# Will this change to a Trainium2 kernel pass its check?

The kernel runs 3 model parts in a row (vith, minicpm2, bitnet) on the 8 cores of one Trainium2 chip. It is written with Tile and Bass and kept as a source tree under src/, which a build step joins into one file. The check builds it, runs it in the instruction-level simulator with the race detector on, and compares the outputs with a reference. The source before the change passes.

## The change

~~~diff
--- a/src/common/exchange.py
+++ b/src/common/exchange.py
@@ -100,8 +100,6 @@
         start += n
         entry = rehearsal.sends[start - 1][1]
     return [k for k, _, _ in rehearsal.sends]
-def to_owners(out, src):
-    return Move(out, src, rearrange="R (S i) c f -> S (c i) R f")
 def partial(out, src):
     return Move(out, src, rearrange="R (S i) f -> S (R i) f")
 def rows_in_dram(out, src):
--- a/src/common/own.py
+++ b/src/common/own.py
@@ -1,21 +1,8 @@
 from src.common.env import BF16, F32, P
 from src.common.groups import OWN
-from src.common.weave import COLUMN, Pause, pe
+from src.common.weave import pe
 def block(ap, b, width):
     return ap[:, b * width : (b + 1) * width]
-def project_own(env, ring, own_t, w, kn, half, width):
-    out = []
-    for b in range(half // width):
-        ps = env.arena.bank(ring, [P, width])
-        for k in range(kn):
-            for g in range(2):
-                c0 = g * half + b * width
-                env.nc.tensor.matmul(ps[64 * g : 64 * g + 64, :], lhsT=own_t[:, k, :], rhs=w[:, k, c0 : c0 + width], start=k == 0, stop=k == kn - 1)
-            if k % 4 == 3:
-                yield pe(width, 4)
-        out.append(ps)
-        yield Pause(cost=(kn % 4) * width * COLUMN)
-    return out
 def sum_own(env, ring, parts, group, half, width):
     out = []
     for b in range(half // width):
@@ -39,9 +26,4 @@
     return column.unsqueeze(len(shape) - 1).to_broadcast(shape)
 def folds(column):
     return column.rearrange("p (g b) -> p g b", g=2)
-def turn_mix(env, ring, got, kd):
-    ps = env.arena.bank(ring, [P, kd, 64], BF16)
-    for k in range(kd):
-        env.nc.tensor.transpose(ps[:, k, :], got[:, k * P : (k + 1) * P], env.consts.ident[0:64, 0:64])
-    return ps
 
--- /dev/null
+++ b/src/common/partials.py
@@ -0,0 +1,15 @@
+from src.common.env import P
+from src.common.exchange import partial
+from src.common.mm import accumulate, over
+def project(env, name, group, ring, port, side, w, kn, width, block=512):
+    parts = []
+    for c in range(group.n):
+        part = env.arena.tile(f"{name}_part{group.name}", [P, width], slots=group.n)
+        for n0 in range(0, width, block):
+            n1 = min(n0 + block, width)
+            ps = env.arena.bank(ring, [P, n1 - n0])
+            yield from accumulate(env, ps[:], over(kn, lambda j: side(j, c), lambda j: w(j, n0, n1)), n1 - n0)
+            env.copy(part[:, n0:n1], ps[:])
+        parts.append(part)
+    port.send([partial(g[:], p[:]) for g, p in zip(port.tiles, parts)])
+
--- a/src/minicpm2/attn.py
+++ b/src/minicpm2/attn.py
@@ -1,7 +1,7 @@
 from src.common.attend import attend
-from src.common.env import P
-from src.common.own import turn_mix
-from src.minicpm2.config import DH, KD, MY_Q
+from src.common.env import BF16, P
+from src.common.weave import Pause
+from src.minicpm2.config import DH, MY_Q
 PLACES = ((0, 0), (0, 64), (1, 0))
 def mix_of(env, group, rings, qkv):
     nc = env.nc
@@ -18,9 +18,14 @@
             units.append((scores, m + 1, lambda c: v[:, c, :], lambda i=i, h=h: mix[:, i, h * DH : (h + 1) * DH]))
     yield from attend(env, f"m{group.name}", rings, units, DH)
     return mix
-def own_mix(env, ring, got):
-    ps = turn_mix(env, ring, got[:].rearrange("p r f -> p (r f)"), KD)
-    mixT = env.arena.tile("m_mixT", [P, KD, 64], slots=2)
-    env.copy(mixT[:], ps[:])
+def turn_mix(env, group, rings, mix):
+    mixT = env.arena.tile(f"m_mixT{group.name}", [P, 2, group.width])
+    env.nc.vector.memset(mixT[64:128, 1, :], 0.0)
+    for j, n in enumerate((P, DH)):
+        ps = env.arena.bank(rings["t"], [n, group.width], BF16)
+        for c in range(group.n):
+            env.nc.tensor.transpose(ps[:, c * P : (c + 1) * P], mix[:, c, j * P : j * P + n], env.consts.ident[:])
+        env.copy(mixT[0:n, j, :], ps[:])
+    yield Pause(cost=0.1 + 0.1 * group.n, wait=0.5)
     return mixT
 
--- a/src/minicpm2/chain.py
+++ b/src/minicpm2/chain.py
@@ -1,8 +1,9 @@
-from src.common.exchange import Landing, to_owners
+from src.common.exchange import Landing
+from src.common.partials import project
 from src.common.weave import need, wait
 from src.minicpm2 import attn, entry, ffn, oproj, qkv
-from src.minicpm2.config import D, DH, KD, MY_Q
-LAG = {"input": {"A": 8.0, "B": 11.0}, "mix": {"0": 4.5, "1": 8.0}, "gather": {"0": 6.0, "1": 12.0}, "sum": {"0": 7.0, "1": 12.0}}
+from src.minicpm2.config import D, KD, KH
+LAG = {"input": {"A": 8.0, "B": 11.0}, "gather": {"0": 6.0, "1": 12.0}, "sum": {"0": 7.0, "1": 12.0}}
 def inputs(env, s, source, rings):
     y0, own = s.y0[source.name], 16 * source.n
     port = env.ports.open(f"m_in{source.name}", [Landing(f"m_hT{source.name}", [128, 8, KD * own])])
@@ -14,19 +15,21 @@
     env.done(f"qkv{source.name}")
 def rest(env, s, g, rings):
     t, own = s.tiles, 16 * g.n
-    port = env.ports.open(f"m_mix{g.name}", [Landing(f"m_gotmix{g.name}", [64, 8, MY_Q * DH], zero=True, view=lambda ap: ap[g.own, :, :])])
-    mix = yield from attn.mix_of(env, g, rings, s.mqkv)
-    port.send([to_owners(port.tile[g.own, :, :], mix[:])])
-    yield wait(LAG["mix"][g.name])
+    mixT = yield from attn.turn_mix(env, g, rings, (yield from attn.mix_of(env, g, rings, s.mqkv)))
+    yield need("m_wo")
+    got = env.ports.open(f"m_o{g.name}", [Landing(f"m_goto{g.name}{c}", [128, D]) for c in range(g.n)])
+    wo = t["m_wo"]
+    yield from project(env, "m_o", g, rings["mm"], got, lambda j, c: mixT[:, j, c * 128 : (c + 1) * 128], lambda j, n0, n1: wo[:, j, n0:n1], 2, D)
+    yield wait(LAG["sum"][g.name])
     ah = env.ports.open(f"m_h{g.name}", [Landing(f"m_h2T{g.name}", [128, 8, KD * own])])
-    yield need("m_wo")
-    x1 = yield from oproj.project_and_norm(env, g, rings, ah, attn.own_mix(env, rings["t"], port.tile), t["m_wo"], s.mx[int(g.name)], s.cols["m"]["g_m"])
+    x1 = yield from oproj.sum_and_norm(env, g, rings, ah, got.tiles, s.mx[int(g.name)], s.cols["m"]["g_m"])
     env.done(f"m_o{g.name}")
     yield wait(LAG["gather"][g.name])
     yield need("m_wup")
     hid = yield from ffn.hidden(env, g, rings["mm"], ah.tile, t["m_wgate"], t["m_wup"])
     got = env.ports.open(f"m_part{g.name}", [Landing(f"m_got{g.name}{c}", [128, D]) for c in range(g.n)])
-    yield from ffn.down(env, g, rings["mm"], got, hid, t["m_wdown"])
+    wd = t["m_wdown"]
+    yield from project(env, "m_d", g, rings["mm"], got, lambda j, c: hid[:, j, c * 128 : (c + 1) * 128], lambda j, n0, n1: wd[:, j, n0:n1], KH, D)
     env.done(f"m_part{g.name}")
     yield wait(LAG["sum"][g.name])
     s.y1[g.name] = yield from ffn.finish(env, g, rings["mm"], got.tiles, x1)
--- a/src/minicpm2/config.py
+++ b/src/minicpm2/config.py
@@ -11,6 +11,6 @@
 EIGHT = ("core_a", "core_b", "hbm")
 SHARDS = {
     "minicpm2_w_q": (None, EIGHT), "minicpm2_w_k": (None, EIGHT), "minicpm2_w_v": (None, EIGHT),
-    "minicpm2_w_gate": (None, EIGHT), "minicpm2_w_up": (None, EIGHT), "minicpm2_w_down": (EIGHT, None),
+    "minicpm2_w_o": (EIGHT, None), "minicpm2_w_gate": (None, EIGHT), "minicpm2_w_up": (None, EIGHT), "minicpm2_w_down": (EIGHT, None),
 }
 
--- a/src/minicpm2/ffn.py
+++ b/src/minicpm2/ffn.py
@@ -1,8 +1,7 @@
 from src.common.env import ACT, ALU, F32, P
-from src.common.exchange import partial
 from src.common.mm import accumulate, over
 from src.common.own import block, sum_own
-from src.minicpm2.config import BLOCK, D, DEPTH, HALF, HM, KD, KH
+from src.minicpm2.config import BLOCK, DEPTH, HALF, HM, KD, KH
 def hidden(env, group, ring, hT, wgate, wup):
     nc, tile, n = env.nc, env.arena.tile, group.width
     env.act_table("silu")
@@ -19,16 +18,6 @@
         yield from accumulate(env, up[:], over(KD, lambda k: wup[:, k, cols], lambda k: four[:, :, k, :]), n)
         nc.vector.tensor_tensor(group.in_order(hid[:, j, :]), group.gathered(act[:]), group.gathered(up[:]), ALU.mult)
     return hid
-def down(env, group, ring, port, hid, wdown):
-    nc, parts = env.nc, []
-    for c in range(group.n):
-        part = env.arena.tile(f"m_part{group.name}", [P, D], slots=group.n)
-        for n0 in range(0, D, 512):
-            ps = env.arena.bank(ring, [P, 512])
-            yield from accumulate(env, ps[:], over(KH, lambda j: hid[:, j, c * P : (c + 1) * P], lambda j: wdown[:, j, n0 : n0 + 512]), 512)
-            env.copy(part[:, n0 : n0 + 512], ps[:])
-        parts.append(part)
-    port.send([partial(g[:], p[:]) for g, p in zip(port.tiles, parts)])
 def finish(env, group, ring, gots, x1):
     y = env.arena.tile(f"m_y{group.name}", [P, HALF])
     for b, ps in enumerate((yield from sum_own(env, ring, gots, group, HALF, BLOCK))):
--- a/src/minicpm2/loads.py
+++ b/src/minicpm2/loads.py
@@ -6,10 +6,11 @@
     s.add("m_wqkv", [P, KD, 384], lambda t: [
         (t[:, :, c0:c1], ins[f"minicpm2_w_{n}"].rearrange("(k p) n -> p k n", p=P))
         for n, c0, c1 in (("q", 0, 192), ("k", 192, 256), ("k", 256, 320), ("v", 320, 384))])
-    s.add("m_wo", [P, KD, D], lambda t: columns(t, ins["minicpm2_w_o"].rearrange("(k p) n -> p k n", p=P), 12))
+    wo = ins["minicpm2_w_o"]
+    s.add("m_wo", [P, 2, D], lambda t: columns(t[:, 0, :], wo[0:128, :], 3) + columns(t[0:64, 1, :], wo[128:192, :], 3))
     for n in ("gate", "up"):
-        s.add(f"m_w{n}", [P, KD, MY_HID], lambda t, n=n: columns(t, ins[f"minicpm2_w_{n}"].rearrange("(k p) n -> p k n", p=P), 4))
-    s.add("m_wdown", [HM, KH, D], lambda t: columns(t, ins["minicpm2_w_down"].rearrange("(k p) n -> p k n", p=HM), 12))
+        s.add(f"m_w{n}", [P, KD, MY_HID], lambda t, n=n: columns(t, ins[f"minicpm2_w_{n}"].rearrange("(k p) n -> p k n", p=P), 2))
+    s.add("m_wdown", [HM, KH, D], lambda t: columns(t, ins["minicpm2_w_down"].rearrange("(k p) n -> p k n", p=HM), 6))
 def vectors(env, vecs):
     return dict(g_a=vecs.add(env.ins["minicpm2_g_a"][:]), g_m=vecs.add(env.ins["minicpm2_g_m"][:]))
 
--- a/src/minicpm2/oproj.py
+++ b/src/minicpm2/oproj.py
@@ -1,14 +1,14 @@
 from src.common.env import ALU, F32, P
 from src.common.norms import combine, inv_sqrt, square_sum
-from src.common.own import block, folds, project_own, turn_own, turned, wide
+from src.common.own import block, folds, sum_own, turn_own, turned, wide
 from src.common.weave import wait
 from src.minicpm2.config import BLOCK, D, DEPTH, HALF, KD
-def project_and_norm(env, group, rings, port, mixT, wo, x, gain):
+def sum_and_norm(env, group, rings, port, gots, x, gain):
     nc, tile = env.nc, env.arena.tile
     own = 16 * group.n
     x1, h, junk = tile(f"m_r{group.name}", [P, HALF], F32), tile("m_h2", [P, HALF], slots=2), tile("m_junk", [P, HALF], slots=2)
     stats = []
-    for b, ps in enumerate((yield from project_own(env, rings["mm"], mixT, wo, KD, HALF, BLOCK))):
+    for b, ps in enumerate((yield from sum_own(env, rings["mm"], gots, group, HALF, BLOCK))):
         st, xb = env.arena.small(), block(x1, b, BLOCK)
         nc.vector.scalar_tensor_tensor(xb, ps[:], DEPTH, block(x, b, BLOCK), ALU.mult, ALU.add)
         square_sum(env, xb, st[:], block(junk, b, BLOCK))
--- a/src/schedule.py
+++ b/src/schedule.py
@@ -14,7 +14,7 @@
 from src.common.rope import swap_matrix, table, table_load
 from src.common.stream import Stream
 from src.common.vectors import Vectors
-from src.common.weave import need, pe, weave
+from src.common.weave import need, pe, wait, weave
 from src.minicpm2 import chain as m_chain
 from src.minicpm2 import entry as m_entry
 from src.minicpm2 import loads as m_loads
@@ -30,7 +30,7 @@
     "warm": [0, 1],
 }
 X = {"mm": "x.mm", "s": "x.s", "t": "x.t"}
-SHOW = False
+SHOW = True
 SECTIONS = [4, 4, 4, 4, 4, 4]
 Y = {"mm": "y.mm", "s": "y.s", "t": "y.t"}
 def emit(tc, ins, outs):
@@ -65,7 +65,7 @@
     s.vecs[1].load()
     loads(env, s, ["v_rows", "v_wo"])
     table_inputs(env, s)
-    loads(env, s, ["v_wup", "v_wdown", "m_wqkv"])
+    loads(env, s, ["v_wup", "v_wdown"])
     env.ports = Ports(env, SECTIONS, env.arena.rehearsal)
     weave(env, [("loads", bulk(env, s)), ("a", express(env, s)), ("b", back(env, s)), ("out", outputs(env, s)), ("cache", cache(env, s))])
 def table_inputs(env, s):
@@ -79,17 +79,18 @@
     s.mqkv = m_qkv.homes(env)
     yield pe(128, 8)
 def bulk(env, s):
+    yield need("v_qkv")
+    loads(env, s, ["m_wqkv", "m_wo"])
+    env.nc.vector.memset(s.tiles["m_wo"][64:128, 1, :], 0.0)
     yield need("v_attnA")
-    loads(env, s, ["m_wo"])
-    yield need("v_oB")
-    loads(env, s, ["m_wgate", "m_wup", "m_wdown", "b_v"])
+    loads(env, s, ["m_wgate", "m_wup", "m_wdown"])
+    yield need("v_oA")
+    loads(env, s, ["b_v", "b_wqkv"])
     yield need("v_downB")
-    loads(env, s, ["b_wqkv", "b_wo"])
+    loads(env, s, ["b_wo", "b_wgate", "b_wup"])
     yield need("m_part0")
     s.qblk = b_attn.home(env)
     env.done("b_qblk")
-    yield need("m_o1")
-    loads(env, s, ["b_wgate", "b_wup"])
     yield need("b_attn")
     loads(env, s, ["b_wd"])
 def express(env, s):
@@ -122,6 +123,7 @@
     nat = [env.stream.load(f"b_kn{i}") for i in range(4)]
     for i in range(12):
         yield need(f"b_kn{i}")
+        yield wait(6.0)
         yield b_cache.turn(env, "z", s.kT, nat[i], i)
         if i < 8:
             nat.append(env.stream.load(f"b_kn{i + 4}"))
--- a/src/vith/attn.py
+++ b/src/vith/attn.py
@@ -1,7 +1,7 @@
 from src.common.attend import attend
-from src.common.env import ALU, P
-from src.common.own import turn_mix, wide
-from src.vith.config import DH, KD, MY_HEADS
+from src.common.env import ACT, BF16, P
+from src.common.weave import Pause
+from src.vith.config import DH, MY_HEADS
 def mix_of(env, group, rings, qkv):
     qT, kT, v = qkv
     mix = env.arena.tile("v_mix", [P, group.n, MY_HEADS * DH], slots=2)
@@ -13,9 +13,13 @@
             units.append((scores, 4, lambda c, h=h: v[:, c, h * DH : (h + 1) * DH], lambda j=j, h=h: mix[:, j, h * DH : (h + 1) * DH]))
     yield from attend(env, f"v{group.name}", rings, units, DH)
     return mix
-def own_mix(env, ring, got, bv):
-    ps = turn_mix(env, ring, got[:].rearrange("p r f -> p (r f)"), KD)
-    mixT = env.arena.tile("v_mixT", [P, KD, 64], slots=2)
-    env.nc.vector.tensor_tensor(mixT[:], ps[:], wide(bv, [P, KD, 64]), ALU.add)
+def turn_mix(env, group, rings, mix, bv):
+    mixT = env.arena.tile(f"v_mixT{group.name}", [DH, MY_HEADS, group.width])
+    for h in range(MY_HEADS):
+        ps = env.arena.bank(rings["t"], [DH, group.width], BF16)
+        for c in range(group.n):
+            env.nc.tensor.transpose(ps[:, c * P : (c + 1) * P], mix[:, c, h * DH : (h + 1) * DH], env.consts.ident[:])
+        env.nc.scalar.activation(mixT[:, h, :], ps[:], ACT.Identity, bias=bv[0:DH, h : h + 1])
+    yield Pause(cost=0.3, wait=0.5)
     return mixT
 
--- a/src/vith/chain.py
+++ b/src/vith/chain.py
@@ -1,9 +1,10 @@
 from src.common.env import ALU, F32
-from src.common.exchange import Landing, to_owners
-from src.common.weave import Pause, wait
+from src.common.exchange import Landing
+from src.common.partials import project
+from src.common.weave import Pause, need, wait
 from src.vith import attn, ffn, ln_in, oproj, qkv
-from src.vith.config import D, DH, GROUPS, KD, MY_HEADS, SCALE
-LAG = {"mix": {"A": 5.0, "B": 8.0}, "gather": {"A": 8.0, "B": 10.0}, "sum": {"A": 9.0, "B": 11.0}}
+from src.vith.config import D, GROUPS, KD, KH, MY_HEADS, SCALE
+LAG = {"gather": {"A": 8.0, "B": 10.0}, "sum": {"A": 9.0, "B": 11.0}}
 def prologue(env, s):
     t, cols = s.tiles, s.cols["v"]
     out, hTs, hs = qkv.homes(env), [env.arena.tile("v_hT", [128, KD, g.width], slots=2) for g in GROUPS], []
@@ -28,19 +29,22 @@
     env.done("v_qkv")
 def chain(env, s, g, rings):
     t, cols, own = s.tiles, s.cols["v"], 16 * g.n
-    am = env.ports.open(f"v_mix{g.name}", [Landing(f"v_gotmix{g.name}", [64, 8, MY_HEADS * DH], zero=True, view=lambda ap: ap[g.own, :, :])])
     mix = yield from attn.mix_of(env, g, rings, s.vqkv)
-    am.send([to_owners(am.tile[g.own, :, :], mix[:])])
     env.done(f"v_attn{g.name}")
-    yield wait(LAG["mix"][g.name])
+    mixT = yield from attn.turn_mix(env, g, rings, mix, cols["bv"])
+    yield need("v_wo")
+    got = env.ports.open(f"v_o{g.name}", [Landing(f"v_goto{g.name}{c}", [128, D]) for c in range(g.n)])
+    wo = t["v_wo"]
+    yield from project(env, "v_o", g, rings["mm"], got, lambda h, c: mixT[:, h, c * 128 : (c + 1) * 128], lambda h, n0, n1: wo[:, h, n0:n1], MY_HEADS, D)
+    yield wait(LAG["sum"][g.name])
     ah = env.ports.open(f"v_h{g.name}", [Landing(f"v_h2T{g.name}", [128, 8, KD * own])])
-    mixT = attn.own_mix(env, rings["t"], am.tile, cols["bv"])
-    base2 = yield from oproj.project_and_norm(env, g, rings, ah, mixT, t["v_wo"], s.base, t["v_rows"][:, 1, :], cols)
+    base2 = yield from oproj.sum_and_norm(env, g, rings, ah, got.tiles, s.base, t["v_rows"][:, 1, :], cols)
     env.done(f"v_o{g.name}")
     yield wait(LAG["gather"][g.name])
     hid = yield from ffn.up(env, g, rings["mm"], ah.tile, t["v_wup"], cols["bup"])
     got = env.ports.open(f"v_part{g.name}", [Landing(f"v_got{g.name}{c}", [128, D]) for c in range(g.n)])
-    yield from ffn.down(env, g, rings["mm"], got, hid, t["v_wdown"])
+    wd = t["v_wdown"]
+    yield from project(env, "v_d", g, rings["mm"], got, lambda j, c: hid[:, j, c * 128 : (c + 1) * 128], lambda j, n0, n1: wd[:, j, n0:n1], KH, D)
     env.done(f"v_down{g.name}")
     yield wait(LAG["sum"][g.name])
     s.y0[g.name] = yield from ffn.finish(env, g, rings["mm"], got.tiles, base2)
--- a/src/vith/config.py
+++ b/src/vith/config.py
@@ -12,7 +12,7 @@
 SHARDS = {
     "vith_w_q": (None, EIGHT), "vith_b_q": (EIGHT,),
     "vith_w_k": (None, EIGHT), "vith_b_k": (EIGHT,),
-    "vith_w_v": (None, EIGHT),
+    "vith_w_v": (None, EIGHT), "vith_b_v": (EIGHT,), "vith_w_o": (EIGHT, None),
     "vith_w_up": (None, EIGHT), "vith_b_up": (EIGHT,),
     "vith_w_down": (EIGHT, None),
 }
--- a/src/vith/ffn.py
+++ b/src/vith/ffn.py
@@ -1,8 +1,7 @@
 from src.common.env import ACT, ALU, P
-from src.common.exchange import partial
 from src.common.mm import accumulate, over
 from src.common.own import block, sum_own
-from src.vith.config import BLOCK, D, HALF, KD, KH
+from src.vith.config import BLOCK, HALF, KD, KH
 def up(env, group, ring, hT, wup, bup):
     env.act_table("gelu")
     hid, own = env.arena.tile("v_hid", [P, KH, group.width], slots=2), 16 * group.n
@@ -13,16 +12,6 @@
         env.act_table("gelu")
         env.nc.scalar.activation(group.in_order(hid[:, j, :]), group.gathered(ps[:]), ACT.Gelu_apprx_tanh, bias=bup[:, j : j + 1])
     return hid
-def down(env, group, ring, port, hid, wdown):
-    nc, parts = env.nc, []
-    for c in range(group.n):
-        part = env.arena.tile("v_part", [P, D], slots=4)
-        for n0, n1 in ((0, 512), (512, 1024), (1024, 1280)):
-            ps = env.arena.bank(ring, [P, n1 - n0])
-            yield from accumulate(env, ps[:], over(KH, lambda j: hid[:, j, c * P : (c + 1) * P], lambda j: wdown[:, j, n0:n1]), n1 - n0)
-            env.copy(part[:, n0:n1], ps[:])
-        parts.append(part)
-    port.send([partial(g[:], p[:]) for g, p in zip(port.tiles, parts)])
 def finish(env, group, ring, gots, base):
     y = env.arena.tile("v_y0", [P, HALF], slots=2)
     for b, ps in enumerate((yield from sum_own(env, ring, gots, group, HALF, BLOCK))):
--- a/src/vith/loads.py
+++ b/src/vith/loads.py
@@ -1,16 +1,16 @@
 from concourse import bass
 from src.common.env import P
 from src.common.stream import columns
-from src.vith.config import D, DH, HALF, KD, KH
+from src.vith.config import D, DH, HALF, KD, KH, MY_HEADS
 def add(env):
     ins, s = env.ins, env.stream
     for m in range(4):
         s.add(f"v_x{m}", [P, D], lambda t, m=m: [(t[:], ins["vith_x"][m * P : (m + 1) * P, :])], item="v_x", slots=4)
     for n in ("q", "k", "v"):
         s.add(f"v_w{n}", [P, KD, 160], lambda t, n=n: [(t[:], ins[f"vith_w_{n}"].rearrange("(k p) n -> p k n", p=P))])
-    s.add("v_wo", [P, KD, D], lambda t: columns(t, ins["vith_w_o"].rearrange("(k p) n -> p k n", p=P), 10))
-    s.add("v_wup", [P, KD, 640], lambda t: columns(t, ins["vith_w_up"].rearrange("(k p) n -> p k n", p=P), 5))
-    s.add("v_wdown", [P, KH, D], lambda t: columns(t, ins["vith_w_down"].rearrange("(k p) n -> p k n", p=P), 10))
+    s.add("v_wo", [DH, MY_HEADS, D], lambda t: columns(t, ins["vith_w_o"].rearrange("(h p) n -> p h n", p=DH), 5))
+    s.add("v_wup", [P, KD, 640], lambda t: columns(t, ins["vith_w_up"].rearrange("(k p) n -> p k n", p=P), 2))
+    s.add("v_wdown", [P, KH, D], lambda t: columns(t, ins["vith_w_down"].rearrange("(k p) n -> p k n", p=P), 5))
     s.add("v_rows", [P, 2, HALF], lambda t: [
         (t[64 * g : 64 * g + 64, i, :], ins[f"vith_b_{n}"][g * HALF : (g + 1) * HALF].partition_broadcast(64))
         for i, n in enumerate(("o", "down")) for g in range(2)])
@@ -29,6 +29,6 @@
 def vectors(env, vecs):
     ins = env.ins
     g_m, b_m = vecs.add(ins["vith_g_m"][:]), vecs.add(ins["vith_b_m"][:])
-    bv, bup = vecs.add(ins["vith_b_v"][:]), vecs.add(ins["vith_b_up"][:])
+    bv, bup = vecs.add(ins["vith_b_v"][:], DH), vecs.add(ins["vith_b_up"][:])
     return dict(g_m=g_m, b_m=b_m, bv=bv, bup=bup)
 
--- a/src/vith/oproj.py
+++ b/src/vith/oproj.py
@@ -1,18 +1,18 @@
 from src.common.env import ALU, F32, P
 from src.common.norms import combine, ln_scale, square_sum
-from src.common.own import block, folds, project_own, turn_own, turned, wide
+from src.common.own import block, folds, sum_own, turn_own, turned, wide
 from src.common.weave import wait
 from src.vith.config import BLOCK, D, HALF, KD
 def residual(env, x_own, b_o):
     base = env.arena.tile("v_base", [P, HALF], F32)
     env.nc.vector.tensor_tensor(base[:], x_own[:], b_o, ALU.add)
     return base
-def project_and_norm(env, group, rings, port, mixT, wo, base, b_down, cols):
+def sum_and_norm(env, group, rings, port, gots, base, b_down, cols):
     nc, tile = env.nc, env.arena.tile
     own = 16 * group.n
     x1, h, junk = tile("v_x1", [P, HALF], F32, slots=2), tile("v_h2", [P, HALF], slots=2), tile("v_junk", [P, HALF], slots=2)
     stats = []
-    for b, ps in enumerate((yield from project_own(env, rings["mm"], mixT, wo, KD, HALF, BLOCK))):
+    for b, ps in enumerate((yield from sum_own(env, rings["mm"], gots, group, HALF, BLOCK))):
         st, xb = env.arena.small(2), block(x1, b, BLOCK)
         nc.vector.scalar_tensor_tensor(xb, ps[:], 1.0, block(base, b, BLOCK), ALU.mult, ALU.add, accum_out=st[:, 0:1])
         square_sum(env, xb, st[:, 1:2], block(junk, b, BLOCK))
~~~

## Review

The diff gives vecs.add a second argument, DH, for vith_b_v in src/vith/loads.py, and the bias bv[0:DH, h : h + 1] is now read by an activation in src/vith/attn.py. The name vecs comes from Vectors, imported in src/schedule.py. Which statements of src/schedule.py create, load and turn these vectors?

~~~text
$ cat -n src/schedule.py | sed -n '20,99p'
20	from src.minicpm2 import loads as m_loads
21	from src.minicpm2 import qkv as m_qkv
22	from src.minicpm2.config import G0, G1
23	from src.vith import chain as v_chain
24	from src.vith import loads as v_loads
25	from src.vith.config import A, B
26	from src.vith.config import HALF as V_HALF
27	BANKS = {
28	    "x.mm": [0, 1], "x.s": [2], "x.t": [3], "y.mm": [4, 5], "y.s": [6], "y.t": [7],
29	    "xy.mm": [0, 1, 4, 5], "xy.s": [2, 6], "xy.t": [3, 7], "z": [6],
30	    "warm": [0, 1],
31	}
32	X = {"mm": "x.mm", "s": "x.s", "t": "x.t"}
33	SHOW = False
34	SECTIONS = [4, 4, 4, 4, 4, 4]
35	Y = {"mm": "y.mm", "s": "y.s", "t": "y.t"}
36	def emit(tc, ins, outs):
37	    ghost, rehearsal = Ghost(), Rehearsal()
38	    program(Env(ghost, ghost, ins, outs, Arena(BANKS, rehearsal), 0))
39	    sends = plan_sections(rehearsal, SECTIONS)
40	    if SHOW:
41	        print("MODEL", [(k, round(t, 1)) for k, (t, _), _ in rehearsal.sends], {k: round(v, 1) for k, v in rehearsal.events.items()})
42	        print("IDLE", round(sum(i[1] for i in rehearsal.idle), 1), [(round(t, 1), round(d, 1), who) for t, d, who in rehearsal.idle if d > 1.5])
43	    with tc.sbuf_pool(name="arena", bufs=1) as sbuf, tc.psum_pool(name="banks", bufs=1) as psum:
44	        pid = tc.nc.gpsimd.partition_id()
45	        with tc.manual_schedule():
46	            program(Env(tc, tc.nc, ins, outs, Arena(BANKS, rehearsal, sbuf, psum, sends), pid))
47	def loads(env, s, names):
48	    for name in names:
49	        s.tiles[name] = env.stream.load(name)
50	def program(env):
51	    s = SimpleNamespace(tiles={}, y0={}, y1={})
52	    env.stream = Stream(env)
53	    v_loads.add(env)
54	    m_loads.add(env)
55	    b_loads.add(env)
56	    env.consts = Consts(env)
57	    s.vecs = (Vectors(env, "early", env.nc.scalar), Vectors(env, "late", env.nc.sync))
58	    s.cols = {"v": v_loads.early_vectors(env, s.vecs[0])}
59	    s.vecs[0].load()
60	    env.consts.more(env)
61	    loads(env, s, ["v_x0", "v_wk", "v_x1", "v_wq", "v_x2", "v_wv", "v_x3"])
62	    s.tiles["v_xown"] = v_loads.own_rows(env)
63	    s.cols["v"].update(v_loads.vectors(env, s.vecs[1]))
64	    s.cols.update(m=m_loads.vectors(env, s.vecs[1]), b=b_loads.vectors(env, s.vecs[1]))
65	    s.vecs[1].load()
66	    loads(env, s, ["v_rows", "v_wo"])
67	    table_inputs(env, s)
68	    loads(env, s, ["v_wup", "v_wdown", "m_wqkv"])
69	    env.ports = Ports(env, SECTIONS, env.arena.rehearsal)
70	    weave(env, [("loads", bulk(env, s)), ("a", express(env, s)), ("b", back(env, s)), ("out", outputs(env, s)), ("cache", cache(env, s))])
71	def table_inputs(env, s):
72	    s.nat = {n: table_load(env, env.ins[f"minicpm2_{n}"], 512, 32) for n in ("cos", "sin")}
73	    s.cs = b_rope.load(env)
74	def tables(env, s):
75	    s.vecs[1].turn()
76	    s.rope = (table(env, "x.t", "m_cos", s.nat["cos"], 512, 32), table(env, "x.t", "m_sin", s.nat["sin"], 512, 32), swap_matrix(env, "swap32", 32))
77	    s.rot = b_rope.rotation(env, s.cs)
78	    s.mx = m_entry.homes(env)
79	    s.mqkv = m_qkv.homes(env)
80	    yield pe(128, 8)
81	def bulk(env, s):
82	    yield need("v_attnA")
83	    loads(env, s, ["m_wo"])
84	    yield need("v_oB")
85	    loads(env, s, ["m_wgate", "m_wup", "m_wdown", "b_v"])
86	    yield need("v_downB")
87	    loads(env, s, ["b_wqkv", "b_wo"])
88	    yield need("m_part0")
89	    s.qblk = b_attn.home(env)
90	    env.done("b_qblk")
91	    yield need("m_o1")
92	    loads(env, s, ["b_wgate", "b_wup"])
93	    yield need("b_attn")
94	    loads(env, s, ["b_wd"])
95	def express(env, s):
96	    yield from v_chain.prologue(env, s)
97	    yield from v_chain.chain(env, s, A, X)
98	    yield from m_chain.inputs(env, s, A, X)
99	    yield from m_chain.rest(env, s, G0, X)
~~~

Lines 57 to 65 put the vectors of v_loads.vectors, bv among them, in the late set, loaded on nc.sync; line 75 turns that set inside tables, which the lines shown do not call. Hazard: the earlier bias read in turn_mix may precede the turn. Where in src/schedule.py is tables called, and what must be done before it?

~~~text
$ cat -n src/schedule.py | sed -n '95,150p'
95	def express(env, s):
96	    yield from v_chain.prologue(env, s)
97	    yield from v_chain.chain(env, s, A, X)
98	    yield from m_chain.inputs(env, s, A, X)
99	    yield from m_chain.rest(env, s, G0, X)
100	    yield from b_chain.chain(env, s, X)
101	def back(env, s):
102	    yield need("v_qkv")
103	    yield from v_chain.chain(env, s, B, Y)
104	    yield from m_chain.inputs(env, s, B, Y)
105	    yield need("qkvA")
106	    yield from m_chain.rest(env, s, G1, Y)
107	def outputs(env, s):
108	    yield need("v_attnA")
109	    yield from tables(env, s)
110	    for event, name, y, g, out, half, again in (
111	        ("b_in", "y10", s.y1, G0, env.outs[1], 768, 1024), ("b_new", "y0A", s.y0, A, env.outs[0], V_HALF, 0),
112	        ("y0B", "y0B", s.y0, B, env.outs[0], V_HALF, 0), ("y11", "y11", s.y1, G1, env.outs[1], 768, 0)):
113	        yield need(event)
114	        rows = yield from gather_rows(env, f"rows_{name}", y[g.name], g, half, again)
115	        if again:
116	            s.x2 = b_entry.residual(env, rows)
117	            env.done("x2")
118	        store_rows(env, rows, out, g, half)
119	def cache(env, s):
120	    yield need("v_oB")
121	    s.kT = b_cache.home(env)
122	    nat = [env.stream.load(f"b_kn{i}") for i in range(4)]
123	    for i in range(12):
124	        yield need(f"b_kn{i}")
125	        yield b_cache.turn(env, "z", s.kT, nat[i], i)
126	        if i < 8:
127	            nat.append(env.stream.load(f"b_kn{i + 4}"))
128	    env.done("b_kT")
~~~

Lines 57 to 65 of src/schedule.py showed the late set holding bv, and line 75 its turn inside tables. The diff calls vecs.add with a second argument, DH. What does Vectors in src/common/vectors.py do in add, load and turn, and does add accept a chunk width and return columns that exist only after turn?

~~~text
$ cat -n src/common/vectors.py | sed -n '1,60p'
1	from src.common.env import BF16, F32, P
2	class Vectors:
3	    def __init__(self, env, name, queue):
4	        self.env, self.queue = env, queue
5	        self.rows = env.arena.tile(f"{name}_rows", [P, P])
6	        self.cols = env.arena.tile(f"{name}_cols", [P, P], F32)
7	        self.moves = []
8	        self.used = 0
9	    def add(self, vec, width=P):
10	        n = vec.shape[0] // width
11	        first, self.used = self.used, self.used + n
12	        assert self.used <= P
13	        self.moves.append((self.rows[first : first + n, 0:width], vec.rearrange("(k w) -> k w", w=width)))
14	        return self.cols[:, first : first + n]
15	    def add_at(self, row, col, vec):
16	        self.moves.append((self.rows[row : row + 1, col : col + vec.shape[0]], vec.rearrange("(k w) -> k w", k=1)))
17	    def load(self):
18	        self.env.nc.vector.memset(self.rows[:], 0.0)
19	        for out, src in self.moves:
20	            self.queue.dma_start(out=out, in_=src)
21	    def turn(self):
22	        env, nc = self.env, self.env.nc
23	        ps = env.arena.bank("x.t", [P, P], BF16)
24	        nc.tensor.transpose(ps[:], self.rows[:], env.consts.ident[:])
25	        nc.vector.tensor_copy(self.cols[:], ps[:])
~~~

Line 9 accepts a width; lines 21 to 25 write the late columns in turn alone, and lines 107 to 109 of src/schedule.py run it after v_attnA. In the diff chain A marks v_attnA done, then runs turn_mix, whose first yield follows its activations. How do need and Pause in the weave module from the diff order those two strands?

~~~text
$ cat -n src/common/weave.py | sed -n '1,80p'
1	from dataclasses import dataclass
2	COLUMN = 0.52e-3
3	FLOOR = 0.06
4	IDLE = 1.5
5	@dataclass
6	class Pause:
7	    cost: float = 0.0
8	    wait: float = 0.0
9	    need: str = None
10	    vec: float = 0.0
11	    heavy: bool = False
12	    bulk: bool = False
13	def pe(columns, count=1, bulk=False):
14	    return Pause(cost=max(columns * COLUMN, FLOOR) * count, bulk=bulk)
15	def wait(us):
16	    return Pause(wait=us)
17	def need(event):
18	    return Pause(need=event)
19	def weave(env, streams):
20	    now, vector = env.now, 0.0
21	    left = {n: [g, now, None, False, False] for n, g in streams}
22	    while left:
23	        starts = {}
24	        for n, one in left.items():
25	            if one[2] in env.events:
26	                one[1], one[2] = max(one[1], env.events[one[2]]), None
27	            if one[2] is None:
28	                starts[n] = max(one[1], vector) if one[3] else one[1]
29	        assert starts, f"streams wait for { {n: one[2] for n, one in left.items()} }"
30	        name = min((n for n in starts if starts[n] <= now), key=lambda n: left[n][4], default=None)
31	        if name is None:
32	            name = min(starts, key=starts.get)
33	            if env.arena.rehearsal:
34	                env.arena.rehearsal.idle.append((now, starts[name] - now, {n: round(starts[n] - now, 1) if n in starts else one[2] for n, one in left.items()}))
35	            if starts[name] - now > IDLE:
36	                env.warm(starts[name] - now)
37	            now = starts[name]
38	        env.tick(now)
39	        try:
40	            p = next(left[name][0])
41	        except StopIteration:
42	            del left[name]
43	            continue
44	        vector = max(vector, now) + p.vec
45	        now += p.cost
46	        left[name][1:] = [now + p.wait, p.need, p.heavy, p.bulk]
47	    return now
~~~

Lines 21 to 25 of src/common/vectors.py write the columns in turn, and line 75 of src/schedule.py is one caller. Is there another caller of turn, or another use of vecs, tables or v_attnA in src/, that could write the late columns before the activation that the diff adds in chain A?

~~~text
$ grep -rnE '\.turn\(|vecs\[|tables\(|v_attn|_cols"|def done|\.done\(' src
src/minicpm2/chain.py:14:    env.done(f"qkv{source.name}")
src/minicpm2/chain.py:24:    env.done(f"m_o{g.name}")
src/minicpm2/chain.py:30:    env.done(f"m_part{g.name}")
src/minicpm2/chain.py:33:    env.done(f"y1{g.name}")
src/schedule.py:58:    s.cols = {"v": v_loads.early_vectors(env, s.vecs[0])}
src/schedule.py:59:    s.vecs[0].load()
src/schedule.py:63:    s.cols["v"].update(v_loads.vectors(env, s.vecs[1]))
src/schedule.py:64:    s.cols.update(m=m_loads.vectors(env, s.vecs[1]), b=b_loads.vectors(env, s.vecs[1]))
src/schedule.py:65:    s.vecs[1].load()
src/schedule.py:74:def tables(env, s):
src/schedule.py:75:    s.vecs[1].turn()
src/schedule.py:82:    yield need("v_attnA")
src/schedule.py:90:    env.done("b_qblk")
src/schedule.py:108:    yield need("v_attnA")
src/schedule.py:109:    yield from tables(env, s)
src/schedule.py:117:            env.done("x2")
src/schedule.py:125:        yield b_cache.turn(env, "z", s.kT, nat[i], i)
src/schedule.py:128:    env.done("b_kT")
src/common/stream.py:37:            env.done(name, self.free + LATENCY)
src/common/vectors.py:6:        self.cols = env.arena.tile(f"{name}_cols", [P, P], F32)
src/common/env.py:42:    def done(self, event, at=0.0):
src/vith/chain.py:13:            s.vecs[0].turn()
src/vith/chain.py:17:    ln_in.turn(env, hs[0:2], hTs[0], cols["g_a"], cols["b_a"])
src/vith/chain.py:22:    ln_in.turn(env, hs[2:4], hTs[1], cols["g_a"], cols["b_a"])
src/vith/chain.py:28:    env.done("v_qkv")
src/vith/chain.py:34:    env.done(f"v_attn{g.name}")
src/vith/chain.py:39:    env.done(f"v_o{g.name}")
src/vith/chain.py:44:    env.done(f"v_down{g.name}")
src/vith/chain.py:47:    env.done(f"y0{g.name}")
src/bitnet/chain.py:9:    env.done("b_in")
src/bitnet/chain.py:14:    env.done("b_new")
src/bitnet/chain.py:17:    pr, raw = yield from attn.turn(env, rings, new.tiles, s.rot, s.kT)
src/bitnet/chain.py:22:    env.done("b_attn")
~~~

The vectors file showed that the late columns are written by turn alone, from line 25. The diff edits chain in src/vith/chain.py but leaves the body of prologue, which express runs first at line 96 of src/schedule.py. Does prologue turn any set of vectors, and what does chain read before its first wait?

~~~text
$ cat -n src/vith/chain.py | sed -n '1,50p'
1	from src.common.env import ALU, F32
2	from src.common.exchange import Landing, to_owners
3	from src.common.weave import Pause, wait
4	from src.vith import attn, ffn, ln_in, oproj, qkv
5	from src.vith.config import D, DH, GROUPS, KD, MY_HEADS, SCALE
6	LAG = {"mix": {"A": 5.0, "B": 8.0}, "gather": {"A": 8.0, "B": 10.0}, "sum": {"A": 9.0, "B": 11.0}}
7	def prologue(env, s):
8	    t, cols = s.tiles, s.cols["v"]
9	    out, hTs, hs = qkv.homes(env), [env.arena.tile("v_hT", [128, KD, g.width], slots=2) for g in GROUPS], []
10	    for m in range(2):
11	        hs.append(ln_in.norm(env, t[f"v_x{m}"]))
12	        if m == 0:
13	            s.vecs[0].turn()
14	            cols["bq_s"] = env.arena.tile("v_bqs", [128, MY_HEADS], F32)
15	            env.nc.vector.tensor_scalar(cols["bq_s"][:], cols["bq"], SCALE, None, ALU.mult)
16	    env.warm(6.0)
17	    ln_in.turn(env, hs[0:2], hTs[0], cols["g_a"], cols["b_a"])
18	    for m in range(2, 4):
19	        hs.append(ln_in.norm(env, t[f"v_x{m}"]))
20	    yield Pause(cost=12.0)
21	    yield from qkv.project_qk(env, GROUPS[0], hTs[0], t["v_wq"], t["v_wk"], cols, out)
22	    ln_in.turn(env, hs[2:4], hTs[1], cols["g_a"], cols["b_a"])
23	    yield from qkv.project_v(env, GROUPS[0], hTs[0], t["v_wv"], out)
24	    yield from qkv.project_qk(env, GROUPS[1], hTs[1], t["v_wq"], t["v_wk"], cols, out)
25	    yield from qkv.project_v(env, GROUPS[1], hTs[1], t["v_wv"], out)
26	    s.base = oproj.residual(env, t["v_xown"], t["v_rows"][:, 0, :])
27	    s.vqkv = out
28	    env.done("v_qkv")
29	def chain(env, s, g, rings):
30	    t, cols, own = s.tiles, s.cols["v"], 16 * g.n
31	    am = env.ports.open(f"v_mix{g.name}", [Landing(f"v_gotmix{g.name}", [64, 8, MY_HEADS * DH], zero=True, view=lambda ap: ap[g.own, :, :])])
32	    mix = yield from attn.mix_of(env, g, rings, s.vqkv)
33	    am.send([to_owners(am.tile[g.own, :, :], mix[:])])
34	    env.done(f"v_attn{g.name}")
35	    yield wait(LAG["mix"][g.name])
36	    ah = env.ports.open(f"v_h{g.name}", [Landing(f"v_h2T{g.name}", [128, 8, KD * own])])
37	    mixT = attn.own_mix(env, rings["t"], am.tile, cols["bv"])
38	    base2 = yield from oproj.project_and_norm(env, g, rings, ah, mixT, t["v_wo"], s.base, t["v_rows"][:, 1, :], cols)
39	    env.done(f"v_o{g.name}")
40	    yield wait(LAG["gather"][g.name])
41	    hid = yield from ffn.up(env, g, rings["mm"], ah.tile, t["v_wup"], cols["bup"])
42	    got = env.ports.open(f"v_part{g.name}", [Landing(f"v_got{g.name}{c}", [128, D]) for c in range(g.n)])
43	    yield from ffn.down(env, g, rings["mm"], got, hid, t["v_wdown"])
44	    env.done(f"v_down{g.name}")
45	    yield wait(LAG["sum"][g.name])
46	    s.y0[g.name] = yield from ffn.finish(env, g, rings["mm"], got.tiles, base2)
47	    env.done(f"y0{g.name}")
~~~

The grep showed two turns of vectors: src/vith/chain.py:13 for the early set and src/schedule.py:75 for the late one. Weave runs a strand up to its next yield, so the chain A activations precede the late turn. Other hazards: SBUF space for the new tiles, need on v_wo. Where are arena tiles and banks defined and placed?

~~~text
$ grep -rnE 'class |def (tile|bank|small|copy|act_table|done|tick|warm|place|open)\b|raise|assert' src/common
src/common/arena.py:20:def place(notes, tries=400):
src/common/arena.py:33:    raise AssertionError(f"arena: no room for {key} ({size} bytes, {first}..{last}): {crowd(items, first, last)}")
src/common/arena.py:51:class Arena:
src/common/arena.py:58:    def tile(self, name, shape, dtype=BF16, slots=1):
src/common/arena.py:63:    def small(self, width=1, dtype=F32):
src/common/arena.py:65:    def bank(self, ring, shape, dtype=F32):
src/common/groups.py:4:class Group:
src/common/stream.py:10:class Stream:
src/common/weave.py:6:class Pause:
src/common/weave.py:29:        assert starts, f"streams wait for { {n: one[2] for n, one in left.items()} }"
src/common/rehearsal.py:1:class Ghost:
src/common/rehearsal.py:11:            raise AttributeError(name)
src/common/rehearsal.py:20:class Rehearsal:
src/common/rehearsal.py:27:    def tile(self, name, shape, dtype, slots):
src/common/consts.py:5:class Consts:
src/common/vectors.py:2:class Vectors:
src/common/vectors.py:12:        assert self.used <= P
src/common/env.py:11:class Env:
src/common/env.py:21:    def act_table(self, name):
src/common/env.py:25:    def copy(self, out, in_, engine=None):
src/common/env.py:32:    def tick(self, now):
src/common/env.py:36:    def warm(self, idle):
src/common/env.py:42:    def done(self, event, at=0.0):
src/common/exchange.py:8:class Landing:
src/common/exchange.py:26:class Move:
src/common/exchange.py:33:class Port:
src/common/exchange.py:40:    def tile(self):
src/common/exchange.py:47:class Ports:
src/common/exchange.py:54:    def open(self, key, landings):
src/common/exchange.py:85:        assert self.order[self.sent - 1] == port.key, (self.order[self.sent - 1], port.key)
src/common/exchange.py:94:    assert sum(sizes) == len(rehearsal.sends), f"{len(rehearsal.sends)} sends: {[k for k, _, _ in rehearsal.sends]}"
~~~

The grep pointed to src/common/arena.py for tile and place, where line 33 raises when a tile finds no room, and to src/common/rehearsal.py for the first pass. How are offsets set from lifetimes, so that late_cols may share bytes before its turn?

~~~text
$ cat -n src/common/arena.py | sed -n '1,80p'
1	from random import Random
2	from concourse import mybir
3	from src.common.env import BF16, F32
4	from src.common.rehearsal import Ghost
5	CAPACITY = 212800
6	ALIGN = 32
7	BANK = 2048
8	def size_of(note):
9	    n = mybir.dt.size(note["dtype"])
10	    for d in note["shape"][1:]:
11	        n *= d
12	    return -(-n // ALIGN) * ALIGN
13	def items_of(notes):
14	    items = {}
15	    for n in notes:
16	        key, size = (n["name"], n["slot"]), size_of(n)
17	        old = items.get(key, (0, n["first"], n["last"]))
18	        items[key] = (max(size, old[0]), min(n["first"], old[1]), max(n["last"], old[2]))
19	    return [(k, *v) for k, v in items.items()]
20	def place(notes, tries=400):
21	    items = items_of(notes)
22	    span = max(i[3] for i in items)[0]
23	    best = None
24	    for n in range(tries):
25	        rng = Random(n)
26	        life, noise = (n % 8) / 4, 0.0 if n < 8 else 0.6
27	        weight = lambda i: i[1] * (1 + life * (i[3][0] - i[2][0]) / span) * (1 + noise * rng.random())
28	        offsets, failed = place_in_order(sorted(items, key=lambda i: (-weight(i), i[0])))
29	        if not failed:
30	            return offsets
31	        best = failed if best is None or failed[1] < best[1] else best
32	    key, size, first, last = best
33	    raise AssertionError(f"arena: no room for {key} ({size} bytes, {first}..{last}): {crowd(items, first, last)}")
34	def place_in_order(items):
35	    done, offsets = [], {}
36	    for key, size, first, last in items:
37	        at = 0
38	        for start, end, f, l in sorted(done):
39	            if f <= last and first <= l and start < at + size and at < end:
40	                at = end
41	        if at + size > CAPACITY:
42	            return None, (key, size, first, last)
43	        done.append((at, at + size, first, last))
44	        offsets[key] = at
45	    return offsets, None
46	def crowd(items, first, last):
47	    moments = sorted({i[2] for i in items if first <= i[2] <= last} | {first})
48	    total, when = max((sum(i[1] for i in items if i[2] <= t <= i[3]), t) for t in moments)
49	    alive = sorted(((i[1], i[0][0]) for i in items if i[2] <= when <= i[3]), reverse=True)
50	    return f"{total} bytes at {when}: {alive[:24]}"
51	class Arena:
52	    def __init__(self, rings, rehearsal, sbuf=None, psum=None, sends=()):
53	        self.rings, self.sbuf, self.psum = rings, sbuf, psum
54	        self.rehearsal = None if sbuf else rehearsal
55	        self.offsets = place(rehearsal.tiles) if sbuf else None
56	        self.sends, self.landings = sends, rehearsal.landings
57	        self.turns = {}
58	    def tile(self, name, shape, dtype=BF16, slots=1):
59	        if self.rehearsal:
60	            return self.rehearsal.tile(name, shape, dtype, slots)
61	        turn = self.turns[name] = self.turns.get(name, -1) + 1
62	        return self.sbuf.tile(shape, dtype, name=name, tag=f"{name}_{turn}", offset=self.offsets[name, turn % slots])
63	    def small(self, width=1, dtype=F32):
64	        return self.tile("small", [128, width], dtype, slots=48)
65	    def bank(self, ring, shape, dtype=F32):
66	        if self.rehearsal:
67	            return Ghost(None, list(shape))
68	        turn = self.turns[ring] = self.turns.get(ring, -1) + 1
69	        bank = self.rings[ring][turn % len(self.rings[ring])]
70	        return self.psum.tile(shape, dtype, name=f"ps_{ring}", tag=f"ps_{ring}_{turn}", offset=bank * BANK)
~~~

Arena lines 44 and 62 give each tile one fixed offset from rehearsed lifetimes; the ordering of a read against a write lies in the libraries and those lines did not show it. The activation of chain A reads late_cols before turn writes it. What do the libraries do with a read of a tile that no earlier instruction wrote?

~~~text
$ grep -rnE '[Uu]ninit|[Uu]nwritten|never written|not written|before (it is |being |any |they are )?writ|without (a |any )?(prior )?writ|read.before.write|no writer|no producer' lib/concourse
(library or docs, not printed)
~~~

That grep gave lib/concourse/bass_interp_rust.pyi:453-465: the simulator checks reads by default and raises on bytes unwritten or belonging to another tensor. Whether the build refuses such a read earlier was not shown. Do the pages on Tile and Bass say what the build does when a tile is read before any write?

~~~text
$ grep -rnE '[Uu]ninit|[Uu]nwritten|never (been )?written|not (yet )?written|before (it|its|any|the|a) .{0,25}(write|written|writer)|no (earlier )?(write|writer|producer)|read first' docs
(library or docs, not printed)
~~~

The docs grep, at docs/trainium-docs/memories/02-psum.md:169 and the vector engine page, showed no build rule for a tile read before any write. The build could still refuse in Tile's own checks. Which lines in the libraries say that a tile read depends on an earlier writer, or raise where it has none?

~~~text
$ grep -rnE '(no|without|missing|lacks).{0,20}(prior|earlier|previous|preceding) (write|writer|def)|(read|reads|reading) .{0,40}(never|nothing|no one|not).{0,15}(wrote|written|write)|before (its|any|a|the) (first )?write|(first|next) (access|use).{0,30}(is a )?read|has no writ|no write' lib/concourse
(library or docs, not printed)
~~~

That grep showed no Tile rule that refuses a read without an earlier writer, so a build refusal stays open, as does the size of the arena. For the bytes of late_cols, which arena.py:38-44 places by rehearsed lifetimes, one question decides: does the lifetime begin at the tile's allocation or at its first access, and can those bytes be another tile's?

~~~text
$ cat -n src/common/rehearsal.py | sed -n '1,50p'
1	class Ghost:
2	    def __init__(self, touch=None, shape=None):
3	        self._touch, self.shape = touch, shape
4	    def _next(self, *args, **named):
5	        for one in (self, *args, *named.values()):
6	            if isinstance(one, Ghost) and one._touch:
7	                one._touch()
8	        return Ghost(self._touch, self.shape)
9	    def __getattr__(self, name):
10	        if name.startswith("__"):
11	            raise AttributeError(name)
12	        return Ghost(self._touch, self.shape)
13	    __call__ = __getitem__ = __add__ = __radd__ = _next
14	    def __enter__(self):
15	        return self
16	    def __exit__(self, *_):
17	        return False
18	    def __iter__(self):
19	        return iter((self,))
20	class Rehearsal:
21	    def __init__(self):
22	        self.time, self.position, self.tiles, self.turns = 0.0, 0, [], {}
23	        self.sends, self.landings, self.events, self.idle = [], {}, {}, []
24	    @property
25	    def now(self):
26	        return self.time, self.position
27	    def tile(self, name, shape, dtype, slots):
28	        self.position += 1
29	        self.turns[name] = turn = self.turns.get(name, -1) + 1
30	        note = {"name": name, "slot": turn % slots, "slots": slots, "shape": list(shape), "dtype": dtype, "first": self.now, "last": self.now}
31	        self.tiles.append(note)
32	        def touch(longer=0.0):
33	            self.position += 1
34	            note["last"] = max(note["last"], (self.time + longer, self.position))
35	        return Ghost(touch, list(shape))
~~~

Rehearsal lines 27 to 35 answer the question: the lifetime begins at allocation and extends by touches, so late_cols keeps its own offset from its allocation through its last rehearsed touch, and the early read meets unwritten bytes. Arena room, the v_wo need and a build refusal stay open. Does the run on the changed kernel stop at the early bias read, or at one of these?

## Verdict

1. The change moves vith's bias bv from own_mix, run after a wait, into turn_mix, where a scalar activation uses it as bias directly after env.done of v_attnA.
2. bv is a slice of late_cols (schedule.py:57,63; vectors.py:14). Line 25 of vectors.py fills it, inside turn. The grep shows two turns of vectors: chain.py:13 for the early set, schedule.py:75 for the late set.
3. Line 75 sits in tables, run by outputs after v_attnA (schedule.py:107-109). Before, chain A yielded wait(5.0) at chain.py:35 between done and own_mix, so outputs could turn the set first.
4. Now no yield lies between done and the activations; turn_mix's one Pause follows them. weave.py:40 runs a strand to its next yield, so both activations of chain A are emitted ahead of turn. A later writer cannot supply an earlier read.
5. late_cols is alive from allocation (rehearsal.py:27-35) at its own offset (arena.py:38-44,62). Its load writes rows alone (vectors.py:17-20), so columns are unwritten. By default the simulator raises on a read of unwritten bytes (bass_interp_rust.pyi:453-465).
6. Vectors.add accepts width DH (vectors.py:9), which closes that point.
7. Open: arena room (arena.py:33), the event for v_wo, sections, and a build refusal; two searches showed no rule for it. The early read weighs most: bad read.

Forecast: bad read.

## The check

~~~text
tile_stack_vith_minicpm2_bitnet.py: 45 modules, 1524 lines
E   concourse.bass_interp.WorkerFailure: Worker process crashed during simulation: 1 (exit code 1), 2 (exit code 1), 3 (exit code 1), 4 (exit code 1), 5 (exit code 1), 6 (exit code 1), 7 (exit code 1), 8 (exit code 1)
E   Worker 1 raised RuntimeError: Attempt to read data for sbuf tensor late_cols_116 (id: 12) accessed memory that's uninitialized [len(self.mem_ids) = 374]
E   caused by RuntimeError: in instruction I-654: OpDebugInfo(OpDebugInfoData { op_name: None, tensorizer_id: None, filename: Some("tile_stack_vith_minicpm2_bitnet.py"), lineno: Some(1192), bass_funcname: Some("vith_attn__turn_mix"), kernel_name: Some("test_tile_stack_vith_minicpm2_bitnet:timed_kernel"), 
E   (The other workers' errors are in this exception's `raised`, and on stderr.)
1 failed
~~~

## Finding the cause

The run stopped at a read of late_cols in vith_attn__turn_mix, uninitialized: the early bias read fires. Now src/vith/chain.py holds the change. Which line at the end of prologue, before v_qkv is marked done, could turn the late set ahead of both chains?

~~~text
$ cat -n src/vith/chain.py | sed -n '1,52p'
1	from src.common.env import ALU, F32
2	from src.common.exchange import Landing
3	from src.common.partials import project
4	from src.common.weave import Pause, need, wait
5	from src.vith import attn, ffn, ln_in, oproj, qkv
6	from src.vith.config import D, GROUPS, KD, KH, MY_HEADS, SCALE
7	LAG = {"gather": {"A": 8.0, "B": 10.0}, "sum": {"A": 9.0, "B": 11.0}}
8	def prologue(env, s):
9	    t, cols = s.tiles, s.cols["v"]
10	    out, hTs, hs = qkv.homes(env), [env.arena.tile("v_hT", [128, KD, g.width], slots=2) for g in GROUPS], []
11	    for m in range(2):
12	        hs.append(ln_in.norm(env, t[f"v_x{m}"]))
13	        if m == 0:
14	            s.vecs[0].turn()
15	            cols["bq_s"] = env.arena.tile("v_bqs", [128, MY_HEADS], F32)
16	            env.nc.vector.tensor_scalar(cols["bq_s"][:], cols["bq"], SCALE, None, ALU.mult)
17	    env.warm(6.0)
18	    ln_in.turn(env, hs[0:2], hTs[0], cols["g_a"], cols["b_a"])
19	    for m in range(2, 4):
20	        hs.append(ln_in.norm(env, t[f"v_x{m}"]))
21	    yield Pause(cost=12.0)
22	    yield from qkv.project_qk(env, GROUPS[0], hTs[0], t["v_wq"], t["v_wk"], cols, out)
23	    ln_in.turn(env, hs[2:4], hTs[1], cols["g_a"], cols["b_a"])
24	    yield from qkv.project_v(env, GROUPS[0], hTs[0], t["v_wv"], out)
25	    yield from qkv.project_qk(env, GROUPS[1], hTs[1], t["v_wq"], t["v_wk"], cols, out)
26	    yield from qkv.project_v(env, GROUPS[1], hTs[1], t["v_wv"], out)
27	    s.base = oproj.residual(env, t["v_xown"], t["v_rows"][:, 0, :])
28	    s.vqkv = out
29	    env.done("v_qkv")
30	def chain(env, s, g, rings):
31	    t, cols, own = s.tiles, s.cols["v"], 16 * g.n
32	    mix = yield from attn.mix_of(env, g, rings, s.vqkv)
33	    env.done(f"v_attn{g.name}")
34	    mixT = yield from attn.turn_mix(env, g, rings, mix, cols["bv"])
35	    yield need("v_wo")
36	    got = env.ports.open(f"v_o{g.name}", [Landing(f"v_goto{g.name}{c}", [128, D]) for c in range(g.n)])
37	    wo = t["v_wo"]
38	    yield from project(env, "v_o", g, rings["mm"], got, lambda h, c: mixT[:, h, c * 128 : (c + 1) * 128], lambda h, n0, n1: wo[:, h, n0:n1], MY_HEADS, D)
39	    yield wait(LAG["sum"][g.name])
40	    ah = env.ports.open(f"v_h{g.name}", [Landing(f"v_h2T{g.name}", [128, 8, KD * own])])
41	    base2 = yield from oproj.sum_and_norm(env, g, rings, ah, got.tiles, s.base, t["v_rows"][:, 1, :], cols)
42	    env.done(f"v_o{g.name}")
43	    yield wait(LAG["gather"][g.name])
44	    hid = yield from ffn.up(env, g, rings["mm"], ah.tile, t["v_wup"], cols["bup"])
45	    got = env.ports.open(f"v_part{g.name}", [Landing(f"v_got{g.name}{c}", [128, D]) for c in range(g.n)])
46	    wd = t["v_wdown"]
47	    yield from project(env, "v_d", g, rings["mm"], got, lambda j, c: hid[:, j, c * 128 : (c + 1) * 128], lambda j, n0, n1: wd[:, j, n0:n1], KH, D)
48	    env.done(f"v_down{g.name}")
49	    yield wait(LAG["sum"][g.name])
50	    s.y0[g.name] = yield from ffn.finish(env, g, rings["mm"], got.tiles, base2)
51	    env.done(f"y0{g.name}")
~~~

Lines 27 to 29 of src/vith/chain.py end prologue, after the projections of both groups and ahead of both chains, so the late turn fits before line 29. Does the read of late_cols then find written bytes, and does anything else in the change stop the kernel?

The message names late_cols, read uninitialized in vith_attn__turn_mix. Its columns are written by Vectors.turn (src/common/vectors.py:25), and for the late set the caller is tables (src/schedule.py, s.vecs[1].turn()), which outputs runs after v_attnA. The change replaced the yield of wait(5.0) between env.done of v_attnA and own_mix by a direct run of turn_mix, src/vith/chain.py:33-34. The weave runs a strand until it yields, so the activations with bias cols["bv"] are emitted before outputs can run tables, and the later write orders nothing for them. The cure is to turn the late set in prologue before v_qkv is marked done, ahead of both chains, and to drop the turn from tables.

~~~diff
--- a/src/schedule.py
+++ b/src/schedule.py
@@ -72,7 +72,6 @@
     s.nat = {n: table_load(env, env.ins[f"minicpm2_{n}"], 512, 32) for n in ("cos", "sin")}
     s.cs = b_rope.load(env)
 def tables(env, s):
-    s.vecs[1].turn()
     s.rope = (table(env, "x.t", "m_cos", s.nat["cos"], 512, 32), table(env, "x.t", "m_sin", s.nat["sin"], 512, 32), swap_matrix(env, "swap32", 32))
     s.rot = b_rope.rotation(env, s.cs)
     s.mx = m_entry.homes(env)
--- a/src/vith/chain.py
+++ b/src/vith/chain.py
@@ -26,6 +26,7 @@
     yield from qkv.project_v(env, GROUPS[1], hTs[1], t["v_wv"], out)
     s.base = oproj.residual(env, t["v_xown"], t["v_rows"][:, 0, :])
     s.vqkv = out
+    s.vecs[1].turn()
     env.done("v_qkv")
 def chain(env, s, g, rings):
     t, cols, own = s.tiles, s.cols["v"], 16 * g.n
~~~

The read of late_cols in turn_mix should find the columns written, since express emits the turn before either vith chain begins and outputs no longer turns the set. The kernel likely passes; arena room is not at issue for the turn, as it adds no SBUF tile.

~~~text
tile_stack_vith_minicpm2_bitnet.py: 45 modules, 1524 lines
Relative error of output 0 in the simulator: 3.750e-03
Relative error of output 1 in the simulator: 4.217e-03
Relative error of output 2 in the simulator: 7.161e-03
1 passed
~~~

The fix was run again with one part left out at a time (lines of the changed kernel):
- src/schedule.py:75: not needed, the check passes without it.
- src/vith/chain.py:29: needed, the last part left.

What is left of the fix, which passes:

~~~diff
--- a/src/vith/chain.py
+++ b/src/vith/chain.py
@@ -26,6 +26,7 @@
     yield from qkv.project_v(env, GROUPS[1], hTs[1], t["v_wv"], out)
     s.base = oproj.residual(env, t["v_xown"], t["v_rows"][:, 0, :])
     s.vqkv = out
+    s.vecs[1].turn()
     env.done("v_qkv")
 def chain(env, s, g, rings):
     t, cols, own = s.tiles, s.cols["v"], 16 * g.n
~~~

## Why

In src/vith/chain.py the change drops the wait(LAG["mix"]) between env.done of v_attnA and the first read of cols["bv"], and turn_mix now reads those columns as an activation bias before its first yield. They lie in late_cols, which Vectors.turn writes (src/common/vectors.py:25). The turn of that set stood in tables, which outputs runs after v_attnA. Since weave runs a strand to its next yield, chain A emits its activations before outputs can run the turn. The changed kernel stopped in vith_attn__turn_mix on uninitialized late_cols. With s.vecs[1].turn() added in prologue before env.done("v_qkv"), the check passed; of the fix that line alone was needed, and the turn in tables could stay. In these runs, reading bv held where a turn of the late set was emitted first, and failed where none was.

Read before the verdict: src/schedule.py:20-99, src/schedule.py:95-150, src/common/vectors.py:1-60, src/common/weave.py:1-80, src/vith/chain.py:1-50, src/common/arena.py:1-80, src/common/rehearsal.py:1-50.
